# Will this change to a Trainium2 kernel pass its check?

The kernel runs 3 model parts in a row (pythia, gemma, granited) on the 8 cores of one Trainium2 chip. It is written with Tile and Bass and kept as a source tree under src/, which a build step joins into one file. The check builds it, runs it in the instruction-level simulator with the race detector on, and compares the outputs with a reference. The source before the change passes.

## The change

~~~diff
--- a/src/common/exchange.py
+++ b/src/common/exchange.py
@@ -77,10 +77,10 @@
                 self.cc.wait_inc(recv, arrivals(rank), acquire=[out])
         (end,) = ends
         self.exchange.sent.append((self, sent, end, source, key))
-    def to_pair(self, halves, mine):
+    def to_pair(self, halves, mine, key=None):
         self.send(lambda rank: [
             (peer, halves[:, rank % 2], mine) for peer in (rank & ~1, rank | 1)
-        ], DMA_ENGINES // 2, halves, mine, lambda rank: DMA_ENGINES)
+        ], DMA_ENGINES // 2, halves, mine, lambda rank: DMA_ENGINES, key)
     def take_own(self, out, source, parts, parts_of, key=None):
         self.send(lambda rank: [(rank, *part) for part in parts_of(rank)], 1, out, source, lambda rank: parts, key)
     def behind_arrival(self, reader):
--- a/src/gemma/layer.py
+++ b/src/gemma/layer.py
@@ -1,6 +1,7 @@
-from src.common.names import BF16, F32
+from src.common.names import BF16, F32, P
 from src.common.program import Layer
 from src.common.rows import RowLayout
+from src.gemma.config import NCH, TC
 from src.gemma.loads import all_loads
 from src.gemma.plan import SCRATCH, WINDOWS
 from src.gemma.tables import build_mask
@@ -28,5 +29,9 @@
     def build_early(self):
         self.open_window("pair")
         build_mask(self)
+        for name in ("ss_x", "r_x"):
+            self.t[name] = self.shelf("tables").tile(name, [P, NCH], F32)
         self.layout = RowLayout(self.nc, self.shelf("sums"), self.shelf("tables"), self.ident)
+    def place_tail(self):
+        self.tile("kv_mine", [P, NCH, 2, TC], BF16, "kv_mine")
 
--- a/src/gemma/plan.py
+++ b/src/gemma/plan.py
@@ -8,9 +8,9 @@
     "w_q": area(106.5, 9, "p_out", "g_k"),
     "w_o": area(115.5, 9, "p_out", "g_mid"),
     "rotary": area(124.5, 2, "p_out", "g_mid"),
-    "gain_row": area(152.5, 4.5, "p_out", "g_attn"),
+    "gain_row": area(152.5, 4.5, "p_out", "p_outb"),
     "gain_a": area(157, 4.5, "p_out", "g_k"),
-    "kv_all": area(161.5, 4, "p_out", "g_o"),
+    "kv_all": area(161.5, 4, "p_out", "g_mid"),
     "mask": area(165.5, 0.75, "p_out", "g_o"),
     "tables": area(166.25, 3.25, "p_out", "g_last"),
     "x_rows": area(169.5, 2.25, "p_out", "g_last"),
@@ -22,32 +22,32 @@
     "xT": area(57.5, 13.5, "g_attn", "g_k"),
     "qT": area(71, 2, "g_attn", "g_o"),
     "kT": area(73, 2, "g_attn", "g_o"),
-    "kv_mine": area(75, 2, "g_attn", "g_o"),
+    "kv_mine": area(55.5, 2, "p_tail", "g_o"),
     "h2T0": area(127.5, 4.5, "g_attn", "g_last"),
-    "h2T": area(132, 13.5, "g_attn", "r1e"),
+    "h2T": area(132, 13.5, "g_attn", "r1d"),
     "a_work": area(174.5, 14, "g_attn", "g_last"),
-    "q_work": area(193, 4, "g_attn", "g_o"),
-    "junk": area(147.5, 5, "g_attn", "g_j"),
+    "q_work": area(152.5, 4, "p_tail", "g_o"),
+    "junk": area(147.5, 5, "p_tail", "g_k"),
     "xT_first": area(188.5, 4.5, "p_out", "g_attn"),
     "small": area(198.5, 8.25, "g_attn", "r2e"),
     "w_gu1a": area(77.5, 15, "g_j", "r0e"),
     "w_gu1b": area(92.5, 4.5, "g_k", "r0e"),
     "w_gu1c": area(97, 7.5, "g_o", "r0e"),
-    "w_gu2a": area(57.5, 13.5, "g_o", "r1e"),
-    "w_gu2b": area(104.5, 10.5, "g_o", "r1e"),
-    "w_gu2c": area(147.5, 3, "g_o", "r1e"),
+    "w_gu2a": area(57.5, 13.5, "g_o", "r1d"),
+    "w_gu2b": area(104.5, 10.5, "g_o", "r1d"),
+    "w_gu2c": area(147.5, 3, "g_o", "r1d"),
     "act0": area(145.5, 1, "g_mid", "g_last"),
-    "act1": area(145.5, 1.5, "g_rows", "r1e"),
+    "act1": area(145.5, 1.5, "g_rows", "r1d"),
     "hid0": area(54.25, 2.25, "g_mid", "g_d3"),
     "hid1": area(47.5, 6.75, "g_rows", "r2e"),
-    "w_down00": area(150.5, 10.25, "g_o", "g_d0"),
+    "w_down00": area(150.5, 10.25, "g_mid", "g_d0"),
     "w_down01": area(115.5, 10.25, "g_late", "g_d1"),
     "w_down02": area(27, 10.25, "g_late", "g_d2"),
     "w_down03": area(37.25, 10.25, "g_last", "g_d3"),
     "w_down10": area(77.5, 10.25, "r1a", "r2e"),
-    "w_down11": area(57.5, 10.25, "r2a", "r2e"),
-    "w_down12": area(104.5, 10.25, "r2a", "r2e"),
-    "w_down13": area(132, 10.25, "r2a", "r2e"),
+    "w_down11": area(57.5, 10.25, "r1e", "r2e"),
+    "w_down12": area(104.5, 10.25, "r1e", "r2e"),
+    "w_down13": area(132, 10.25, "r1e", "r2e"),
     "recv0": area(188.5, 4.5, "g_last", "r0a"),
     "recv1": area(87.75, 4.5, "r1b", "r2e"),
     "recv2": area(92.25, 4.5, "r1b", "r2e"),
--- a/src/gemma/qkv.py
+++ b/src/gemma/qkv.py
@@ -33,7 +33,7 @@
     L.nc.scalar.activation(L.kv_mine[:, c], L.ps_kv[c][:], ACTF.Copy, scale=L.r_x[:, c : c + 1])
 def step_kvx(L, c):
     halves = L.kv_all[:, c].rearrange("p h m f -> p h (m f)")
-    L.pair.to_pair(halves, L.kv_mine[:, c].rearrange("p m f -> p (m f)"))
+    L.pair.to_pair(halves, L.kv_mine[:, c].rearrange("p m f -> p (m f)"), ("kv", c))
 def rotate(L, c, who, multiply):
     by = []
     for i, tag in enumerate(("by_cos", "by_sin")):
--- a/src/gemma/stage_attention.py
+++ b/src/gemma/stage_attention.py
@@ -16,28 +16,29 @@
     "rb": oproj.step_rb, "x1": oproj.step_x1, "yc": oproj.step_yc, "tz": oproj.step_tz, "rc": oproj.step_rc,
     "rd": oproj.step_rd, "h": oproj.step_h, "th2": oproj.step_th2, "he": oproj.step_he, "hx": oproj.step_hx,
     "w": up.step_w, "u": up.step_u, "g": up.step_g, "gm": up.step_gm,
-    "add_one_to_gains": add_one_to_gains, "take_x_rows": take_x_rows, "rows": lambda L: L.open_window("rows"),
+    "add_one_to_gains": add_one_to_gains, "xr": take_x_rows, "rows": lambda L: L.open_window("rows"),
 }
 STEPS = """
-sq0 rs0 rp0 kve0 kvx0 tx10 sq1 tx11 xe10 xe11 tx12 rs1
-xe12 rp1 k1 q0 v1 rq0 qa1 kve1 rk0 kvx1 take_x_rows rows sq2 tx20 tx21 xe20 tx22 enter_j q1 xe22 xe21 tq0 tk0 qe0 qa2 ke0
-rq1 s0 k2 th0 mm0 ex0 tx30 sq3 v2 pn0 rs2 xe30 rp2 tp0 tx31 q2 xe31 pe0 rs3 rk1 kve2 a0 tx32
-kvx2 me0 tq1 o00 qe1 o01 od00 o02 oc01 o03 od02 tk1 oc03 o04 ke1 o05 xe32 px00 rp3 o06 oc05 s1
-od06 o07 th1 od04 k3 oc07 mm1 px01 enter_k ex1 v3 pn1 rq2 qa3 kve3 kvx3 add_one_to_gains rk2 tq2 tp1 q3 pe1 qe2 tk2 a1
-ke2 rq3 me1 enter_o s2 o10 th2 o11 ap0 oc11 mm2 od10 ex2 tq3 o12 o13 ya0 od12 qe3 pn2 ts0 oc13 yg0 o14
-o15 ra0 tp2 rk3 rb0 oc15 o16 o17 warm5 px10 oc17 x10 pe2 tk3 od14 yc0 a2 od16 me2 tz0 ke3 px11 o20 rc0
-s3 rd0 od20 o21 o22 h0 oc21 o23 th3 o24 th20 mm3 o25 warm4 he0 od24 ex3 hx0 pn3 tp3 o26 pe3 od26 oc23
-o27 oc25 a3 oc27 warm4 ap1 me3 px21 o30 ya1 o31 oc31 ts1 o32 ra1 yg1 o33 rb1 od22 oc33 x11 px20 o34
-o35 od30 yc1 od32 tz1 px30 enter_mid w0 load_third rc1 rd1 h1 g0 oc35 th21 u0 he1 hx1 gm0 o36 od36 ap2 ya2 ts2 o37 ra2
-w1 rb2 oc37 od34 yg2 px31 x12 yc2 tz2 enter_late g1 u1 rc2 rd2 h2 gm1 w2 th22 g2 he2 hx2 u2 gm2 w3 g3 u3 gm3
-w4 g4 ap3 enter_last ya3 u4 gm4 ts3 ra3 yg3 rb3 x13 w5 g5 yc3 tz3 u5 gm5 rc3 rd3 h3 w6 g6 th23 he3 hx3 open_end u6 gm6
-early w7 g7 u7 gm7 w8 g8 u8 gm8
+rows tq0 qe0 rk0 tx10 xe10 tk0 ke0 tx11 s0 xe11 th0 tx12 mm0 xe12 ex0 xr0 xr1 xr2 pn0 tp0 pe0 k1 a0 me0
+o00 od00 o01 oc01 o02 od02 o03 oc03 px00 o04 od04 o05 oc05 o06 od06 o07 oc07 px01
+tx20 v1 xe20 kve1 kvx1 tx21 xe21 tx22 xe22 enter_j qa1 rs2 rp2 q1 sq3 rq1 k2 v2 xr3 kve2 kvx2 tx30 xe30 tx31 xe31
+rs3 rp3 rk1 tq1 qe1 tk1 ke1 ap0 ya0 yg0 s1 th1 tx32 xe32 enter_k mm1 ts0 ra0 rb0 ex1 qa2 x10 pn1 yc0 tp1 pe1 tz0
+rc0 rd0 a1 me1 q2 h0 rq2 th20 he0 hx0 add_one_to_gains
+k3 rk2 tk2 ke2 tq2 qe2 o10 od10 o11 oc11 s2 th2 o12 od12 o13 oc13 px10 mm2 v3 ex2 kve3 kvx3 o14 od14 o15 oc15 pn2
+o16 od16 o17 oc17 px11 tp2 pe2 qa3 a2 me2 q3 rq3 enter_o o20 od20 o21 oc21 tq3 qe3 o22 od22 o23 oc23 px20 rk3
+o24 od24 o25 oc25 tk3 ke3 o26 od26 o27 oc27 px21 s3 th3 mm3 ex3 pn3
+enter_mid w0 load_third g0 tp3 pe3 u0 gm0 a3 me3 ap1 ya1 yg1 w1 g1 ts1 ra1 rb1 x11 u1 gm1 yc1 tz1 rc1 rd1 h1
+o30 od30 o31 oc31 o32 od32 o33 oc33 px30 th21 he1 hx1 o34 od34 o35 oc35 o36 od36 o37 oc37 px31 w2 g2 u2 gm2
+ap2 ya2 yg2 enter_late ts2 ra2 rb2 x12 w3 g3 yc2 tz2 rc2 rd2 h2 u3 gm3 th22 he2 hx2 w4 g4 u4 gm4 ap3 enter_last ya3 yg3
+ts3 ra3 rb3 x13 w5 g5 yc3 tz3 rc3 rd3 h3 u5 gm5 th23 he3 hx3 open_end w6 g6 u6 gm6 early w7 g7 u7 gm7 w8 g8 u8 gm8
 """
 def enter_j(L):
-    L.exchange.settle_key("x_rows")
+    for c in range(3):
+        L.exchange.settle_key(("x_rows", c))
     L.arena.enter("g_j")
     L.loads.until("gate_up10")
 def enter_k(L):
+    L.exchange.settle_key(("x_rows", 3))
     L.arena.enter("g_k")
     L.loads.until("gate_up11")
 def enter_o(L):
@@ -50,6 +51,8 @@
     for key in ("gate_up22", "w_down00"):
         L.loads.until(key)
 def enter_mid(L):
+    for c in range(NCH):
+        L.exchange.settle_key(("kv", c))
     L.arena.enter("g_mid")
     L.hid = {0: L.place("hid0", [P, MJ, 1, TC], BF16)}
 def enter_late(L):
@@ -68,11 +71,11 @@
 def first_steps(L, y0):
     L.x = y0
     step = lambda do: lambda *numbers: do(L, *numbers)
-    return {name: step(TABLE[name]) for name in ("tx", "xe", "k", "v", "qa")}
+    steps = {name: step(TABLE[name]) for name in "tx xe sq rs rp k v kve kvx qa q rq".split()}
+    return {**steps, "exp": lambda: L.nc.scalar.preload_act_table_set("exp_and_others")}
 def run(L, others):
     alloc_rows(L)
     L.qT = L.place("qT", [P, 2, NCH, TC], BF16)
     L.kT = L.place("kT", [P, 2, NCH, TC], BF16)
-    L.kv_mine = L.place("kv_mine", [P, NCH, 2, TC], BF16)
     run_script(STEPS, {**TABLE, **others, "open_end": open_first}, L, nc=L.nc)
 
--- a/src/gemma/tables.py
+++ b/src/gemma/tables.py
@@ -14,15 +14,12 @@
     L.gain_a = L.place("gain_a", [P, KD, TC], BF16)
     L.nc.vector.tensor_scalar(L.gain_a[:], raw[:].unsqueeze(2).to_broadcast([P, KD, TC]), 1.0, None, ALU.add)
 def alloc_rows(L):
-    L.ss_x = L.small("ss_x", [P, NCH], F32)
-    L.r_x = L.small("r_x", [P, NCH], F32)
     L.gains = L.small("gains", [P, 3, DS], F32)
     L.x1 = L.small("x1", [P, NCH, DS], F32)
 def add_one_to_gains(L):
     L.nc.gpsimd.tensor_scalar(L.gains[:], L.gains_raw[:], 1.0, None, ALU.add)
-def take_x_rows(L):
-    for c in range(NCH):
-        L.x.own_rows(L.pair, L.x_rows[:, c, :], c, DS, "x_rows")
+def take_x_rows(L, c):
+    L.x.own_rows(L.pair, L.x_rows[:, c, :], c, DS, ("x_rows", c))
 def rotary(L, i, c):
     return L.rotary[0][:, i, 0, :] if c == 0 else L.rotary[1][:, i, c - 1, :]
 
--- a/src/granited/stage_decoder.py
+++ b/src/granited/stage_decoder.py
@@ -14,13 +14,13 @@
 )
 ORDERS = (
     "kv q score r0b open0 L2 soft V20 turn mix r0c L1 tanh V21 M2 U30 U31 G3 V30 input out "
-    "r0d L9 V31 M3 U40 U41 G4 V40 V41 M4 gate_up silu r0e L5 U50 U51 G5 V50 V51 M5 down send ahead "
-    "next0 next1 next2 next3 U60",
-    "r1a L5 kv q score r1b W1 L3 O soft V60 turn mix r1c L2 tanh U61 G6 V61 M6 U70 U71 G7 out r1d L2 V70 V71 M7 U80 U81 G8 "
-    "gate_up silu r1e L4 V80 V81 M8 D10 D11 X10 down send ahead next0 next1 next2 next3 D20 D21 X20 D30 D31 X30",
-    "r2a open1 W1 L1 kv q score r2b W1 L1 soft D12 turn mix tanh D13 X11 D22 D23 X21 D32 D33 X31 r2c W1 L5 out "
-    "D14 D15 X12 D24 D25 X22 D34 D35 X32 D16 D17 X13 D26 D27 X23 r2d gate_up silu D36 D37 X33 S1 N1 F1 S2 N2 F2 "
-    "r2e down last S3 N3 F3 stores_behind Y1 Y2 Y3",
+    "r0d L9 V31 M3 U40 U41 G4 V40 V41 M4 gate_up silu r0e L5 U50 U51 G5 V50 V51 M5 U60 U61 G6 down send ahead "
+    "next0 next1 next2 next3 V60 V61 M6",
+    "r1a L5 kv q score r1b W1 L3 O soft U70 turn mix r1c L2 tanh U71 G7 V70 V71 M7 out r1d L2 U80 U81 G8 V80 V81 M8 "
+    "gate_up silu r1e L4 W1 D10 D11 X10 D20 D21 X20 D30 D31 X30 down send ahead next0 next1 next2 next3",
+    "r2a open1 W1 L1 kv q score r2b W1 L1 soft D12 turn mix tanh D13 X11 D22 D23 X21 D32 D33 X31 r2c L5 out "
+    "D14 D15 X12 D24 D25 X22 D34 D35 X32 r2d gate_up silu D16 D17 X13 D26 D27 X23 D36 D37 X33 S1 N1 F1 "
+    "r2e down last S2 N2 F2 S3 N3 F3 stores_behind Y1 Y2 Y3",
 )
 def begin(L, y):
     L.nc.scalar.preload_act_table_set(LN_EXP)
--- a/src/pythia/plan.py
+++ b/src/pythia/plan.py
@@ -18,16 +18,16 @@
     "mixt": area(185, 3, "p_attn", "p_outb"),
     "mix": area(188, 1.25, "p_attn", "p_up"),
     "tables": area(189.25, 3.75, "p_norm", "p_up"),
-    "small": area(193, 13.75, "p_norm", "p_outb"),
+    "small": area(193, 13.75, "p_norm", "p_tail"),
     "w_down0": area(0, 25, "p_up", "p_out"),
     "w_o0": area(25, 7.5, "p_up", "p_out"),
     "w_down1": area(32.5, 25, "p_up", "p_outb"),
     "w_o1": area(127.5, 7.5, "p_up", "p_outb"),
     "hid": area(142.5, 10, "p_up", "p_outb"),
-    "xbs": area(135, 5, "p_out", "p_outb"),
-    "xs": area(140, 2.5, "p_out", "p_outb"),
-    "got": area(57.5, 20, "p_out", "p_outb"),
-    "part": area(174.5, 7.5, "p_out", "p_outb"),
+    "xbs": area(135, 5, "p_out", "p_tail"),
+    "xs": area(140, 2.5, "p_out", "p_tail"),
+    "got": area(57.5, 20, "p_out", "p_tail"),
+    "part": area(174.5, 7.5, "p_out", "p_tail"),
     "warming": banks(7, 1, "p_norm"),
     "vectors": banks(0, 1, "p_norm"),
     "angles": banks(4, 1, "p_norm"),
@@ -38,7 +38,7 @@
     "scores": banks(0, 8, "p_attn", "p_up"),
     "mixed": banks(0, 3, "p_attn", "p_up"),
     "up": banks(0, 2, "p_up"),
-    "summed": banks(0, 8, "p_out", "p_outb"),
+    "summed": banks(0, 8, "p_out", "p_tail"),
 }
 SCORES, MIXED = (0, 1, 4, 4), (0, 0, 2, 2)
 SPLIT = D // 2
--- a/src/pythia/stage_out.py
+++ b/src/pythia/stage_out.py
@@ -7,7 +7,7 @@
 from src.pythia.plan import REGIONS, SPLIT
 SCRIPT = (
     "m0 s0 m1 s1 r0 g0 gain m2 s2 r1 g1 early m3 half s3 r2 g2 m4 load s4 r3 g3 m5 load s5 r4 g4 m6 s6 r5 g5 m7 s7 m8 s8 m9 s9 r6 g6 "
-    "tx00 tx01 xe00 xe01 tx02 xe02 k0 v0 qa0 r7 g7 r8 r9 g9"
+    "tail tx00 tx01 xe00 xe01 sq0 tx02 xe02 rs0 rp0 k0 v0 kve0 kvx0 sq1 exp qa0 q0 sq2 r7 g7 rq0 rs1 rp1 r8 r9 g9"
 )
 def load_residual(L):
     nc, ins = L.nc, L.ins
--- a/src/schedule.py
+++ b/src/schedule.py
@@ -10,7 +10,7 @@
 from src.pythia import stage_norm as pythia_norm
 from src.pythia import stage_out as pythia_out
 from src.pythia.plan import WINDOWS
-STAGES = "p_norm p_attn p_up p_out p_outb g_attn g_j g_k g_o g_mid g_late g_last g_d0 g_d1 g_d2 g_d3 g_rows".split()
+STAGES = "p_norm p_attn p_up p_out p_outb p_tail g_attn g_j g_k g_o g_mid g_late g_last g_d0 g_d1 g_d2 g_d3 g_rows".split()
 STAGES += [f"r{l}{part}" for l in range(3) for part in "abcde"]
 STAGES.insert(STAGES.index("r0b"), "r0s")
 SHARED = {
@@ -22,6 +22,9 @@
 def half(program, gemma):
     program.arena.enter("p_outb")
     gemma.loads.until("gate_up00")
+def tail(program, gemma):
+    program.arena.enter("p_tail")
+    gemma.place_tail()
 def run(program):
     enter = program.arena.enter
     pythia, gemma, granited = Layer(program, "pythia", WINDOWS), Gemma(program), Granited(program)
@@ -37,6 +40,7 @@
     pythia_out.run(pythia, {
         **gemma_attention.first_steps(gemma, pythia.y), "gain": lambda: spread_gain_a(gemma),
         "early": gemma.build_early, "half": lambda: half(program, gemma), "load": lambda: gemma.loads.some(1),
+        "tail": lambda: tail(program, gemma),
     })
     enter("g_attn")
     gemma_attention.run(gemma, {"early": lambda L: granited.load_early()})
~~~

## Review

The diff moves several areas in src/gemma/plan.py and adds a stage p_tail between p_outb and g_attn. From that hunk: what are all the areas, with their first and last stages?

~~~text
$ cat -n src/gemma/plan.py | sed -n '1,80p'
1	from src.common.arena import area, banks
2	from src.common.exchange import Spec
3	from src.common.names import CORES, P
4	from src.gemma.config import DS, NCH, TC
5	AREAS = {
6	    "w_k": area(97.5, 4.5, "p_out", "g_k"),
7	    "w_v": area(102, 4.5, "p_out", "g_k"),
8	    "w_q": area(106.5, 9, "p_out", "g_k"),
9	    "w_o": area(115.5, 9, "p_out", "g_mid"),
10	    "rotary": area(124.5, 2, "p_out", "g_mid"),
11	    "gain_row": area(152.5, 4.5, "p_out", "g_attn"),
12	    "gain_a": area(157, 4.5, "p_out", "g_k"),
13	    "kv_all": area(161.5, 4, "p_out", "g_o"),
14	    "mask": area(165.5, 0.75, "p_out", "g_o"),
15	    "tables": area(166.25, 3.25, "p_out", "g_last"),
16	    "x_rows": area(169.5, 2.25, "p_out", "g_last"),
17	    "sums": area(171.75, 2.75, "p_out", "r2e"),
18	    "w_gu0a": area(0, 9, "p_outb", "r0c"),
19	    "w_gu0b": area(9, 9, "p_outb", "r0c"),
20	    "w_gu0c": area(18, 9, "p_outb", "r0c"),
21	    "part_o": area(45, 9, "g_attn", "g_late"),
22	    "xT": area(57.5, 13.5, "g_attn", "g_k"),
23	    "qT": area(71, 2, "g_attn", "g_o"),
24	    "kT": area(73, 2, "g_attn", "g_o"),
25	    "kv_mine": area(75, 2, "g_attn", "g_o"),
26	    "h2T0": area(127.5, 4.5, "g_attn", "g_last"),
27	    "h2T": area(132, 13.5, "g_attn", "r1e"),
28	    "a_work": area(174.5, 14, "g_attn", "g_last"),
29	    "q_work": area(193, 4, "g_attn", "g_o"),
30	    "junk": area(147.5, 5, "g_attn", "g_j"),
31	    "xT_first": area(188.5, 4.5, "p_out", "g_attn"),
32	    "small": area(198.5, 8.25, "g_attn", "r2e"),
33	    "w_gu1a": area(77.5, 15, "g_j", "r0e"),
34	    "w_gu1b": area(92.5, 4.5, "g_k", "r0e"),
35	    "w_gu1c": area(97, 7.5, "g_o", "r0e"),
36	    "w_gu2a": area(57.5, 13.5, "g_o", "r1e"),
37	    "w_gu2b": area(104.5, 10.5, "g_o", "r1e"),
38	    "w_gu2c": area(147.5, 3, "g_o", "r1e"),
39	    "act0": area(145.5, 1, "g_mid", "g_last"),
40	    "act1": area(145.5, 1.5, "g_rows", "r1e"),
41	    "hid0": area(54.25, 2.25, "g_mid", "g_d3"),
42	    "hid1": area(47.5, 6.75, "g_rows", "r2e"),
43	    "w_down00": area(150.5, 10.25, "g_o", "g_d0"),
44	    "w_down01": area(115.5, 10.25, "g_late", "g_d1"),
45	    "w_down02": area(27, 10.25, "g_late", "g_d2"),
46	    "w_down03": area(37.25, 10.25, "g_last", "g_d3"),
47	    "w_down10": area(77.5, 10.25, "r1a", "r2e"),
48	    "w_down11": area(57.5, 10.25, "r2a", "r2e"),
49	    "w_down12": area(104.5, 10.25, "r2a", "r2e"),
50	    "w_down13": area(132, 10.25, "r2a", "r2e"),
51	    "recv0": area(188.5, 4.5, "g_last", "r0a"),
52	    "recv1": area(87.75, 4.5, "r1b", "r2e"),
53	    "recv2": area(92.25, 4.5, "r1b", "r2e"),
54	    "recv3": area(96.75, 4.5, "r1b", "r2e"),
55	    "part0": area(193, 4.5, "g_d0", "r0a"),
56	    "part1": area(193, 4.5, "r1e", "r2e"),
57	    "o_mine": area(174.5, 2.25, "g_d0", "r2e"),
58	    "work": area(176.75, 3.5, "g_d0", "r2e"),
59	    "rows1": area(43, 4.5, "r2a", "r2e"),
60	    "rows2": area(161.5, 4.5, "r2a", "r2e"),
61	    "rows3": area(188.5, 4.5, "r2a", "r2e"),
62	    "acc": banks(0, 4, "p_out", "g_last"),
63	    "turned": banks(4, 2, "p_out", "g_last"),
64	    "short": banks(6, 2, "p_out", "g_last"),
65	    "acc_beside": banks(0, 2, "g_d0", "r2e"),
66	    "turned_beside": banks(2, 1, "g_d0", "r2e"),
67	    "short_beside": banks(3, 1, "g_d0", "r2e"),
68	}
69	for c in range(NCH):
70	    AREAS[f"recv_o{c}"] = area(27 + 4.5 * c, 4.5, "g_attn", "g_mid" if c < NCH - 1 else "g_late")
71	GATE_UP = (
72	    ((0, 6, "w_gu0a"), (6, 12, "w_gu0b"), (12, 18, "w_gu0c")),
73	    ((0, 10, "w_gu1a"), (10, 13, "w_gu1b"), (13, 18, "w_gu1c")),
74	    ((0, 9, "w_gu2a"), (9, 16, "w_gu2b"), (16, 18, "w_gu2c")),
75	)
76	SCRATCH = {
77	    "junk": {"junk": 1}, "q_work": {"by_cos": 1, "by_sin": 1, "rotated": 4},
78	    "a_work": {
79	        "s": 2, "prob": 2, "probT": 2, "mix_mine": 2, "yg": 2, "junk_y": 1, "h2": 1, "h2_left": 1, "x1t": 3,
80	        "neg_max": 3, "sums": 3, "inv": 3, "st": 4, "su": 4, "r1": 4, "r2": 4,
~~~

The plan lists the areas by offset, length, first stage and last stage; whether the last stage is inclusive was not shown. Candidate hazards: kv_mine at 55.5 beside w_down1 and hid0, q_work under w_down00, and the reordered px, ap, he and hx steps; the diff names he and hx as oproj functions. From those names: what do the oproj steps read, write and wait for?

~~~text
$ cat -n src/gemma/oproj.py | sed -n '1,80p'
1	from src.common.exchange import GATHER
2	from src.common.names import ALU, BF16, CORES, F32, P
3	from src.common.norms import inverse_root_pool, mean_plus_eps, square_sum
4	from src.common.pe import accumulate, product, transposes
5	from src.common.rows import ROWS
6	from src.gemma.config import D, DS, EPS
7	def step_o(L, c, b):
8	    ps = L.ps_y[c, b] = L.acc([P, DS])
9	    accumulate(L.nc, ps[:], [
10	        (L.mix_mine[c][:, half, :], L.w_o[half][:, b * DS : (b + 1) * DS]) for half in range(2)
11	    ])
12	def o_part(L, c):
13	    if c not in L.part_o:
14	        L.exchange.settle_key(("part_o", c - 2))
15	        L.part_o[c] = L.place("part_o", [P, CORES, DS], BF16, bufs=2)
16	    return L.part_o[c]
17	def step_od(L, c, b):
18	    L.nc.vector.tensor_copy(o_part(L, c)[:, b, :], L.ps_y[c, b][:])
19	def step_oc(L, c, b):
20	    L.nc.scalar.copy(o_part(L, c)[:, b, :], L.ps_y[c, b][:])
21	def step_px(L, c, half):
22	    blocks = slice(4 * half, 4 * half + 4)
23	    L.layout.scatter(L.rows, L.t[f"recv_o{c}"][:, blocks, :], L.part_o[c][:, blocks, :], ("part_o", c))
24	def row_sum(L, sums):
25	    total = L.turned([P, 1], F32)
26	    L.layout.row_sums(total, sums)
27	    return total
28	def row_mean(L, r, total):
29	    mean_plus_eps(L.nc, r[:], total[:], D, EPS)
30	def power(L, r):
31	    inverse_root_pool(L.nc, r[:], r[:], L.consts.columns[-0.5][:])
32	def step_ap(L, c):
33	    L.ps_sum[c] = L.short([P, DS])
34	    L.layout.add_parts(L.ps_sum[c], L.t[f"recv_o{c}"])
35	def step_ya(L, c):
36	    L.st_mine[0, c] = L.scratch("st", [P, 1], F32)
37	    junk = L.scratch("junk_y", [P, DS], BF16)
38	    square_sum(L.nc, junk[:], L.ps_sum[c][:], L.st_mine[0, c][:])
39	def step_yg(L, c):
40	    L.yg[c] = L.scratch("yg", [P, DS], F32)
41	    L.nc.vector.tensor_tensor(L.yg[c][:], L.ps_sum[c][:], L.gains[:, 0, :], ALU.mult)
42	def step_ts(L, c):
43	    L.total[0, c] = row_sum(L, L.st_mine[0, c])
44	def step_ra(L, c):
45	    L.r1[c] = L.scratch("r1", [P, 1], F32)
46	    row_mean(L, L.r1[c], L.total[0, c])
47	def step_rb(L, c):
48	    power(L, L.r1[c])
49	def step_x1(L, c):
50	    L.nc.vector.scalar_tensor_tensor(
51	        L.x1[:, c, :], L.yg[c][:], L.r1[c][:], L.x_rows[:, c, :], ALU.mult, ALU.add
52	    )
53	def step_yc(L, c):
54	    L.st_mine[1, c] = L.scratch("su", [P, 1], F32)
55	    junk = L.scratch("junk_y", [P, DS], BF16)
56	    square_sum(L.nc, junk[:], L.x1[:, c, :], L.st_mine[1, c][:])
57	def step_tz(L, c):
58	    L.total[1, c] = row_sum(L, L.st_mine[1, c])
59	def step_rc(L, c):
60	    L.r2[c] = L.scratch("r2", [P, 1], F32)
61	    row_mean(L, L.r2[c], L.total[1, c])
62	def step_rd(L, c):
63	    power(L, L.r2[c])
64	def step_h(L, c):
65	    L.h2[c] = L.scratch("h2", [P, DS], BF16)
66	    L.nc.vector.scalar_tensor_tensor(
67	        L.h2[c][:], L.x1[:, c, :], L.r2[c][:], L.gains[:, 1, :], ALU.mult, ALU.mult
68	    )
69	    L.h2_left[c] = L.scratch("h2_left", [P, 2, CORES, ROWS], BF16)
70	    left = L.h2[c][:, 2 * P :].rearrange("p (m o f) -> p m o f", m=2, o=1)
71	    own = L.layout.own_block[:].rearrange("p (m b f) -> p m b f", m=1, f=1)
72	    shape = [P, 2, CORES, ROWS]
73	    L.nc.vector.tensor_tensor(
74	        L.h2_left[c][:], left.to_broadcast(shape), own.to_broadcast(shape), ALU.mult
75	    )
76	def step_th2(L, c):
77	    tp = L.ps_h[c] = L.turned([P, 2, P])
78	    transposes(L.nc, [(tp[:, j, :], L.h2[c][:, j * P : (j + 1) * P]) for j in range(2)], L.ident[:])
79	    left = L.ps_left[c] = L.short([P, 2, ROWS])
80	    for m in range(2):
~~~

The diff gives to_pair a key and settles it in enter_mid, and xr now sends one chunk per key. From the hunk in src/common/exchange.py: how are sends counted, settled and waited for?

~~~text
$ cat -n src/common/exchange.py | sed -n '1,80p'
1	from typing import NamedTuple
2	import concourse.bass as bass
3	from concourse.libnrt import PhysicalAddress, get_dma_mask_from_physical, logical_to_physical_core_id
4	from src.common.names import CORES, ENG, GROUP
5	from src.common.order import no_dep
6	GATHER = "R p f -> S p R f"
7	SCATTER = "R p S f -> S p R f"
8	RING = 64
9	IN_FLIGHT = 6
10	DMA_ENGINES = 16
11	class Spec(NamedTuple):
12	    buffers: dict
13	    arrivals: int
14	    counted: bool = False
15	    @property
16	    def slots(self):
17	        return self.arrivals + (IN_FLIGHT if self.counted else 0)
18	class Exchange:
19	    def __init__(self, tc):
20	        self.tc, self.nc = tc, tc.nc
21	        self.sent = []
22	        self.seen = []
23	        self.windows = 0
24	    def open(self, name, buffers, slots, counted=False):
25	        self.windows += 1
26	        return Window(self, name, buffers, slots, counted)
27	    def settle(self, left=0):
28	        while len(self.sent) > left:
29	            self.wait_sent(0)
30	    def settle_key(self, key):
31	        for i in reversed(range(len(self.sent))):
32	            if self.sent[i][4] == key:
33	                self.wait_sent(i)
34	    def wait_sent(self, i):
35	        window, slot, n, source, _ = self.sent.pop(i)
36	        window.cc.wait_inc(slot, n, acquire_for_writing=[source], block_collective=True)
37	        window.free_sent.append(slot)
38	class Window:
39	    def __init__(self, exchange, name, buffers, slots, counted):
40	        self.exchange, self.counted = exchange, counted
41	        every = [b[:] for b in buffers]
42	        sems = RING if exchange.windows == 1 else slots
43	        with exchange.tc.collective(replica_groups=GROUP, sems=sems, shared_outs=every, stream=name) as cc:
44	            cc.wait_entry_barrier(synchronizes=every)
45	        self.cc, self.free, self.free_sent = cc, list(cc.sems)[-slots:], []
46	    def slot(self):
47	        return self.free.pop(0)
48	    def sent_slot(self):
49	        if not self.counted:
50	            return None
51	        self.exchange.settle(IN_FLIGHT - 1)
52	        return self.free_sent.pop() if self.free_sent else self.slot()
53	    def gather(self, out, in_, pattern, key=None, **sizes):
54	        self._broadcast("repeat", out, in_, pattern, key, sizes)
55	    def scatter(self, out, in_, pattern, key=None, **sizes):
56	        self._broadcast("rearrange", out, in_, pattern, key, sizes)
57	    def _broadcast(self, form, out, in_, pattern, key, sizes):
58	        sent, recv = self.sent_slot(), self.slot()
59	        inc = self.cc.remote_dma_broadcast_einops(
60	            out, in_, remote_sem=recv, local_sem=sent, sizes=sizes or None, **{form: pattern}
61	        )
62	        self.exchange.seen.append(self.cc.wait_inc(recv, inc, acquire=[out]).ins)
63	        if self.counted:
64	            n = self.exchange.nc.gpsimd.remote_dma_broadcast_local_sem_inc
65	            self.exchange.sent.append((self, sent, n, in_, key))
66	        else:
67	            self.exchange.seen.append(self.cc.last_trigger.ins)
68	    def send(self, moves_of, engines, out, source, arrivals, key=None):
69	        sent, recv = self.sent_slot(), self.slot()
70	        ends = set()
71	        for arm in self.exchange.tc.SwitchCoreId([ENG.Pool], n=128):
72	            rank = arm.logical % CORES
73	            moves = moves_of(rank)
74	            self.cc.remote_dma_fused(transfers_to(arm, moves, recv.sem, engines), local_sem=sent)
75	            ends.add(len(moves) * engines)
76	            if arrivals(rank):
77	                self.cc.wait_inc(recv, arrivals(rank), acquire=[out])
78	        (end,) = ends
79	        self.exchange.sent.append((self, sent, end, source, key))
80	    def to_pair(self, halves, mine):
~~~

Lines 39-41 and 66-67 of src/gemma/oproj.py show yg and h reading L.gains. The new STEPS put yg0, h0 and he0 ahead of add_one_to_gains, which stood before yg0. This is the first hazard. Who else writes or reads gains, and where is run_script defined?

~~~text
$ grep -rnE 'gains|def run_script|run_script\(|preload_act_table_set|warm' src
src/pythia/plan.py:31:    "warming": banks(7, 1, "p_norm"),
src/pythia/stage_attention.py:26:    run_script(BESIDE_QKV, {**TABLE, "n": mlp_norm}, L, bulk=qkv_woven(L))
src/pythia/stage_attention.py:31:    run_script(BESIDE_UP, TABLE, L, bulk=up_woven(L))
src/pythia/stage_norm.py:24:    bank = L.bank("warming")
src/pythia/stage_norm.py:25:    L.warm_up = lambda n: L.consts.warm_up(bank, n)
src/pythia/stage_norm.py:26:    L.warm_up(10)
src/pythia/stage_norm.py:83:    run_script(ORDER, {
src/pythia/stage_norm.py:86:        "t": lambda i, part: turn(L, i, part), "w": lambda n: L.warm_up(n), "vec": lambda: turn_norm_vectors(L),
src/gemma/layer.py:27:        self.loads.until("gains")
src/gemma/tables.py:19:    L.gains = L.small("gains", [P, 3, DS], F32)
src/gemma/tables.py:21:def add_one_to_gains(L):
src/gemma/tables.py:22:    L.nc.gpsimd.tensor_scalar(L.gains[:], L.gains_raw[:], 1.0, None, ALU.add)
src/gemma/stage_attention.py:7:from src.gemma.tables import add_one_to_gains, alloc_rows, take_x_rows
src/gemma/stage_attention.py:19:    "add_one_to_gains": add_one_to_gains, "take_x_rows": take_x_rows, "rows": lambda L: L.open_window("rows"),
src/gemma/stage_attention.py:26:od06 o07 th1 od04 k3 oc07 mm1 px01 enter_k ex1 v3 pn1 rq2 qa3 kve3 kvx3 add_one_to_gains rk2 tq2 tp1 q3 pe1 qe2 tk2 a1
src/gemma/stage_attention.py:28:o15 ra0 tp2 rk3 rb0 oc15 o16 o17 warm5 px10 oc17 x10 pe2 tk3 od14 yc0 a2 od16 me2 tz0 ke3 px11 o20 rc0
src/gemma/stage_attention.py:29:s3 rd0 od20 o21 o22 h0 oc21 o23 th3 o24 th20 mm3 o25 warm4 he0 od24 ex3 hx0 pn3 tp3 o26 pe3 od26 oc23
src/gemma/stage_attention.py:30:o27 oc25 a3 oc27 warm4 ap1 me3 px21 o30 ya1 o31 oc31 ts1 o32 ra1 yg1 o33 rb1 od22 oc33 x11 px20 o34
src/gemma/stage_attention.py:65:    "warm": lambda L, n: L.consts.warm_up(L.acc([P, 512]), n), "enter_j": enter_j, "enter_k": enter_k, "enter_o": enter_o, "enter_mid": enter_mid, "load_third": load_third, "enter_late": enter_late,
src/gemma/stage_attention.py:77:    run_script(STEPS, {**TABLE, **others, "open_end": open_first}, L, nc=L.nc)
src/gemma/loads.py:9:def gains(L):
src/gemma/loads.py:10:    L.gains_raw = L.shelf("tables").tile("gains_raw", [P, 3, DS], BF16)
src/gemma/loads.py:12:    return Load("gains", L.gains_raw, [
src/gemma/loads.py:13:        (L.gains_raw[:, i, :], L.ins[name][:].rearrange("(b o f) -> b o f", b=CORES, o=1).to_broadcast(rows))
src/gemma/loads.py:66:    yield gains(L)
src/gemma/stage_down.py:31:    nc.vector.tensor_tensor(L.y2[c][:], L.ps_y2[c][:], L.gains[:, 2, :], ALU.mult)
src/gemma/oproj.py:41:    L.nc.vector.tensor_tensor(L.yg[c][:], L.ps_sum[c][:], L.gains[:, 0, :], ALU.mult)
src/gemma/oproj.py:67:        L.h2[c][:], L.x1[:, c, :], L.r2[c][:], L.gains[:, 1, :], ALU.mult, ALU.mult
src/common/order.py:3:def run_script(script, table, *args, bulk=iter(()), nc=None):
src/common/consts.py:19:    def warm_up(self, bank, n):
src/common/columns.py:21:        run_script(script, {
src/granited/tables.py:37:        self.gains = take("gains", [128, 2, LAYERS, 16], BF16)
src/granited/tables.py:39:            L.stream.load(nc.scalar, self.gains[:, which], L.ins[name].rearrange("l (q j) -> q l j", q=128))
src/granited/plan.py:14:    "warming": banks(0, 1, "r1a", "r2e"),
src/granited/stage_decoder.py:26:    L.nc.scalar.preload_act_table_set(LN_EXP)
src/granited/stage_decoder.py:41:    L.nc.scalar.preload_act_table_set(LN_EXP)
src/granited/stage_decoder.py:47:        run_script(order, {
src/granited/stage_decoder.py:53:            "w": lambda *digits: L.consts.warm_up(L.bank("warming"), int("".join(map(str, digits)))),
src/granited/stage_decoder.py:58:            "tanh": lambda: L.nc.scalar.preload_act_table_set(TANH), "input": lambda: L.residual.load(L.tables.x_own),
src/granited/residual.py:32:    gain = L.tables.gains[:, which, l, :].unsqueeze(2).to_broadcast([128, 16, B])
~~~

Old order had add_one_to_gains ahead of yg0; whether reading a tile with no writer stops the build or only the simulator is open. What in lib does Tile say or do about reads of unwritten or uninitialised tiles?

~~~text
$ grep -rnE '[Uu]ninit|never written|unwritten|before (it is |being )?written|not been written|no writer|without.*writ|[Rr]ead before' lib/concourse
(library or docs, not printed)
~~~

The search of src/ showed that src/gemma/tables.py:22 is the writer of L.gains, and lib/concourse/bass_interp_rust.pyi:453-464 says that, with check_uninitialized_reads at its default of True, a read of unwritten bytes raises. Line 3 of src/common/order.py defines run_script: does it emit steps in the order written, so that yg0 truly precedes the write?

~~~text
$ cat -n src/common/order.py | sed -n '1,50p'
1	from contextlib import nullcontext
2	from concourse import mybir
3	def run_script(script, table, *args, bulk=iter(()), nc=None):
4	    for word in script.split():
5	        if word.isdigit():
6	            for _ in range(int(word)):
7	                next(bulk, None)
8	            continue
9	        cut = next(n for n in (len(word) - 1, len(word) - 2, len(word)) if word[:n] in table)
10	        name, digits = word[:cut], word[cut:]
11	        numbers = [int(digits)] if digits.startswith("-") else map(int, digits)
12	        with nc.named_scope(word) if nc else nullcontext():
13	            table[name](*args, *numbers)
14	    for _ in bulk:
15	        pass
16	def no_dep(tc, later, earlier, why):
17	    tc.declare_no_dep(later, earlier, reason=why)
18	def behind(tc, later, earlier, why):
19	    tc.add_manual_dep(
20	        later, earlier.name, mybir.DependencyInfo(mybir.DependencyClass.Sync, mybir.DependencyReason.DATA), reason=why
21	    )
22	def see_all(tc, engine, done):
23	    nop = engine.nop()
24	    for ins in done:
25	        behind(tc, nop.ins, ins, "wait here, not at the exit")
~~~

The next hazard is a build failure ahead of any simulation, from areas that now meet. The plan imports area from src/common/arena.py: is the last stage inclusive, and what checks or waits occur when a stage is entered or a tile placed?

~~~text
$ cat -n src/common/arena.py | sed -n '1,80p'
1	from itertools import combinations
2	from typing import NamedTuple
3	import concourse.bass as bass
4	from src.common.names import F32, P, size_of
5	KB = 1024
6	SBUF_BYTES = 831 * 256
7	BANK = 2048
8	PSUM_BYTES = 8 * BANK
9	DMA_ALIGN = 256
10	class Area(NamedTuple):
11	    start: int
12	    size: int
13	    first: str
14	    last: str
15	    banks: bool = False
16	    def meets(self, other):
17	        return self.start < other.start + other.size and other.start < self.start + self.size
18	def area(start_kb, size_kb, first, last=None):
19	    return Area(int(start_kb * KB), int(size_kb * KB), first, last or first)
20	def banks(start, count, first, last=None):
21	    return Area(start * BANK, count * BANK, first, last or first, banks=True)
22	class Arena:
23	    def __init__(self, tc, stages, plans):
24	        self.tc, self.order = tc, {stage: n for n, stage in enumerate(stages)}
25	        self.areas = {(owner, name): a for owner, plan in plans.items() for name, a in plan.items()}
26	        self.now, self.stage = 0, stages[0]
27	        self.check()
28	    def check(self):
29	        for who, a in self.areas.items():
30	            assert a.start + a.size <= (PSUM_BYTES if a.banks else SBUF_BYTES), f"area {who} ends too high"
31	        sbuf = {who: a for who, a in self.areas.items() if not a.banks}
32	        for (x, a), (y, b) in combinations(sbuf.items(), 2):
33	            together = self.order[a.first] <= self.order[b.last] and self.order[b.first] <= self.order[a.last]
34	            assert not (together and a.meets(b)), (
35	                f"areas {x} and {y} are live together and share bytes; free then: "
36	                + str(self.free(max(a.first, b.first, key=self.order.get)))
37	            )
38	    def free(self, stage):
39	        n, at, gaps = self.order[stage], 0, []
40	        live = [a for a in self.areas.values() if not a.banks and self.order[a.first] <= n <= self.order[a.last]]
41	        for a in sorted(live) + [Area(SBUF_BYTES, 0, stage, stage)]:
42	            if a.start > at:
43	                gaps.append((at / KB, (a.start - at) / KB))
44	            at = max(at, a.start + a.size)
45	        return gaps
46	    def __enter__(self):
47	        self._sb = self.tc.tile_pool(name="arena", bufs=1)
48	        self._ps = self.tc.tile_pool(name="banks", bufs=1, space=bass.MemoryType.PSUM)
49	        self.sb, self.ps = self._sb.__enter__(), self._ps.__enter__()
50	        return self
51	    def __exit__(self, *args):
52	        self._ps.__exit__(*args)
53	        self._sb.__exit__(*args)
54	    def enter(self, stage):
55	        assert self.order[stage] >= self.now, stage
56	        self.now, self.stage = self.order[stage], stage
57	    def tile(self, owner, name, shape, dtype, at, bufs):
58	        a = self.areas[owner, name]
59	        assert self.order[a.first] <= self.now <= self.order[a.last], f"{owner}'s area {name} is not live"
60	        slot = -(-size_of(shape, dtype) // BANK) * BANK if a.banks else size_of(shape, dtype)
61	        assert at + bufs * slot <= a.size, f"{owner}'s area {name} is too small"
62	        place = f"{owner}_{name}_{at}"
63	        pool = self.ps if a.banks else self.sb
64	        return pool.tile(list(shape), dtype, name=place, tag=place, bufs=bufs, offset=a.start + at)
65	class Places:
66	    def __init__(self, arena, owner):
67	        self.arena, self.owner, self.shelves = arena, owner, {}
68	    def place(self, area, shape, dtype, at=0, bufs=1):
69	        assert at % 32 == 0, (area, at)
70	        return self.arena.tile(self.owner, area, shape, dtype, at, bufs)
71	    def bank(self, area, shape=(P, 512), dtype=F32, n=0):
72	        return self.arena.tile(self.owner, area, shape, dtype, n * BANK, 1)
73	    def ring(self, area, shape, dtype=F32):
74	        return self.arena.tile(self.owner, area, shape, dtype, 0, self.arena.areas[self.owner, area].size // BANK)
75	    def shelf(self, area):
76	        if area not in self.shelves:
77	            self.shelves[area] = Shelf(self, area)
78	        return self.shelves[area]
79	class Shelf:
80	    def __init__(self, places, area):
~~~

The diff moves w_down00 to start at g_mid, and a loop in src/gemma/stage_attention.py loads until w_down00. From that hunk: what do enter_o, enter_mid and load_third do in detail, and is w_down00 placed before its stage?

~~~text
$ cat -n src/gemma/stage_attention.py | sed -n '1,78p'
1	from src.common.names import BF16, P
2	from src.common.order import run_script
3	from src.gemma import attention, oproj, qkv
4	from src.gemma import stage_up as up
5	from src.gemma.config import MJ, NCH, TC
6	from src.gemma.stage_down import open_first
7	from src.gemma.tables import add_one_to_gains, alloc_rows, take_x_rows
8	TABLE = {
9	    "sq": qkv.step_sq, "rs": qkv.step_rs, "rp": qkv.step_rp, "tx": qkv.step_tx, "xe": qkv.step_xe, "k": qkv.step_k,
10	    "v": qkv.step_v, "kve": qkv.step_kve, "kvx": qkv.step_kvx, "rk": qkv.step_rk, "qa": qkv.step_qa,
11	    "q": qkv.step_q, "rq": qkv.step_rq, "tk": qkv.step_tk, "tq": qkv.step_tq, "ke": qkv.step_ke, "qe": qkv.step_qe,
12	    "s": attention.step_s, "th": attention.step_th, "mm": attention.step_mm, "ex": attention.step_ex,
13	    "pn": attention.step_pn, "tp": attention.step_tp, "pe": attention.step_pe, "a": attention.step_a,
14	    "me": attention.step_me, "o": oproj.step_o, "od": oproj.step_od, "oc": oproj.step_oc, "px": oproj.step_px,
15	    "ap": oproj.step_ap, "ya": oproj.step_ya, "yg": oproj.step_yg, "ts": oproj.step_ts, "ra": oproj.step_ra,
16	    "rb": oproj.step_rb, "x1": oproj.step_x1, "yc": oproj.step_yc, "tz": oproj.step_tz, "rc": oproj.step_rc,
17	    "rd": oproj.step_rd, "h": oproj.step_h, "th2": oproj.step_th2, "he": oproj.step_he, "hx": oproj.step_hx,
18	    "w": up.step_w, "u": up.step_u, "g": up.step_g, "gm": up.step_gm,
19	    "add_one_to_gains": add_one_to_gains, "take_x_rows": take_x_rows, "rows": lambda L: L.open_window("rows"),
20	}
21	STEPS = """
22	sq0 rs0 rp0 kve0 kvx0 tx10 sq1 tx11 xe10 xe11 tx12 rs1
23	xe12 rp1 k1 q0 v1 rq0 qa1 kve1 rk0 kvx1 take_x_rows rows sq2 tx20 tx21 xe20 tx22 enter_j q1 xe22 xe21 tq0 tk0 qe0 qa2 ke0
24	rq1 s0 k2 th0 mm0 ex0 tx30 sq3 v2 pn0 rs2 xe30 rp2 tp0 tx31 q2 xe31 pe0 rs3 rk1 kve2 a0 tx32
25	kvx2 me0 tq1 o00 qe1 o01 od00 o02 oc01 o03 od02 tk1 oc03 o04 ke1 o05 xe32 px00 rp3 o06 oc05 s1
26	od06 o07 th1 od04 k3 oc07 mm1 px01 enter_k ex1 v3 pn1 rq2 qa3 kve3 kvx3 add_one_to_gains rk2 tq2 tp1 q3 pe1 qe2 tk2 a1
27	ke2 rq3 me1 enter_o s2 o10 th2 o11 ap0 oc11 mm2 od10 ex2 tq3 o12 o13 ya0 od12 qe3 pn2 ts0 oc13 yg0 o14
28	o15 ra0 tp2 rk3 rb0 oc15 o16 o17 warm5 px10 oc17 x10 pe2 tk3 od14 yc0 a2 od16 me2 tz0 ke3 px11 o20 rc0
29	s3 rd0 od20 o21 o22 h0 oc21 o23 th3 o24 th20 mm3 o25 warm4 he0 od24 ex3 hx0 pn3 tp3 o26 pe3 od26 oc23
30	o27 oc25 a3 oc27 warm4 ap1 me3 px21 o30 ya1 o31 oc31 ts1 o32 ra1 yg1 o33 rb1 od22 oc33 x11 px20 o34
31	o35 od30 yc1 od32 tz1 px30 enter_mid w0 load_third rc1 rd1 h1 g0 oc35 th21 u0 he1 hx1 gm0 o36 od36 ap2 ya2 ts2 o37 ra2
32	w1 rb2 oc37 od34 yg2 px31 x12 yc2 tz2 enter_late g1 u1 rc2 rd2 h2 gm1 w2 th22 g2 he2 hx2 u2 gm2 w3 g3 u3 gm3
33	w4 g4 ap3 enter_last ya3 u4 gm4 ts3 ra3 yg3 rb3 x13 w5 g5 yc3 tz3 u5 gm5 rc3 rd3 h3 w6 g6 th23 he3 hx3 open_end u6 gm6
34	early w7 g7 u7 gm7 w8 g8 u8 gm8
35	"""
36	def enter_j(L):
37	    L.exchange.settle_key("x_rows")
38	    L.arena.enter("g_j")
39	    L.loads.until("gate_up10")
40	def enter_k(L):
41	    L.arena.enter("g_k")
42	    L.loads.until("gate_up11")
43	def enter_o(L):
44	    L.arena.enter("g_o")
45	    for key in ("gate_up12", "gate_up20"):
46	        L.loads.until(key)
47	def load_third(L):
48	    section = L.loads.until("gate_up21")
49	    L.stream.hold_section(section, L.h2_arrived, "leave the DMA engines to the exchanges of the first chunk")
50	    for key in ("gate_up22", "w_down00"):
51	        L.loads.until(key)
52	def enter_mid(L):
53	    L.arena.enter("g_mid")
54	    L.hid = {0: L.place("hid0", [P, MJ, 1, TC], BF16)}
55	def enter_late(L):
56	    L.arena.enter("g_late")
57	    for key in ("w_down01", "w_down02"):
58	        L.loads.until(key)
59	def enter_last(L):
60	    for c in (2, 3):
61	        L.exchange.settle_key(("part_o", c))
62	    L.arena.enter("g_last")
63	    L.loads.until("w_down03")
64	TABLE.update({
65	    "warm": lambda L, n: L.consts.warm_up(L.acc([P, 512]), n), "enter_j": enter_j, "enter_k": enter_k, "enter_o": enter_o, "enter_mid": enter_mid, "load_third": load_third, "enter_late": enter_late,
66	    "enter_last": enter_last,
67	})
68	def first_steps(L, y0):
69	    L.x = y0
70	    step = lambda do: lambda *numbers: do(L, *numbers)
71	    return {name: step(TABLE[name]) for name in ("tx", "xe", "k", "v", "qa")}
72	def run(L, others):
73	    alloc_rows(L)
74	    L.qT = L.place("qT", [P, 2, NCH, TC], BF16)
75	    L.kT = L.place("kT", [P, 2, NCH, TC], BF16)
76	    L.kv_mine = L.place("kv_mine", [P, NCH, 2, TC], BF16)
77	    run_script(STEPS, {**TABLE, **others, "open_end": open_first}, L, nc=L.nc)
~~~

Line 66 of src/gemma/loads.py yields the gains load, and enter_o calls loads.until. In which order do the loads come, and where does each take its memory?

~~~text
$ cat -n src/gemma/loads.py | sed -n '1,80p'
1	from src.common.names import BF16, CORES, P
2	from src.common.stream import Load
3	from src.common.weights import Weight, by_partition, stacked
4	from src.gemma.config import D, DS, HD, JG, KD, MJ, NCH, NG, TC
5	from src.gemma.plan import GATE_UP
6	def gain_row(L):
7	    L.gain_row = L.place("gain_row", [1, D], BF16)
8	    return Load("gain_row", L.gain_row, [(L.gain_row[:], L.ins["g_a"][:].unsqueeze(0))])
9	def gains(L):
10	    L.gains_raw = L.shelf("tables").tile("gains_raw", [P, 3, DS], BF16)
11	    rows = [CORES, P // CORES, DS]
12	    return Load("gains", L.gains_raw, [
13	        (L.gains_raw[:, i, :], L.ins[name][:].rearrange("(b o f) -> b o f", b=CORES, o=1).to_broadcast(rows))
14	        for i, name in enumerate(("g_a2", "g_m", "g_m2"))
15	    ])
16	def rotary_tables(L, c):
17	    n, chunks = (1, slice(0, 1)) if c == 0 else (NCH - 1, slice(1, NCH))
18	    table = L.place("rotary", [P, 2, n, P], BF16, c * 512)
19	    L.rotary.append(table)
20	    return Load(f"rotary{c}", table, [
21	        (table[:, i], L.ins[name][:, :].rearrange("(c t) e -> t c e", t=TC)[:, chunks])
22	        for i, name in enumerate(("cos", "sin"))
23	    ])
24	def gate_up(L, g, n, per, pace):
25	    cols = JG * P
26	    first, end, where = GATE_UP[g][n]
27	    w = L.place(where, [P, end - first, 2, cols], BF16)
28	    L.w_gu.setdefault(g, {}).update((k, (w, k - first)) for k in range(first, end))
29	    srcs = [
30	        L.ins[name][:, g * cols : (g + 1) * cols].rearrange("(r f) c -> r f c", r=CORES)
31	        for name in ("w_gate", "w_up")
32	    ]
33	    moves = []
34	    for j in range(2):
35	        ks = [k for k in range(first, min(end, 2 * CORES)) if k % 2 == j]
36	        for part in (ks[i : i + per] for i in range(0, len(ks), per)):
37	            moves += [
38	                (
39	                    w[:, part[0] - first : part[-1] - first + 1 : 2, m, :],
40	                    src[part[0] // 2 : part[-1] // 2 + 1, j * P : (j + 1) * P, :].rearrange("r p c -> p r c"),
41	                )
42	                for m, src in enumerate(srcs)
43	            ]
44	    for k in range(max(first, 2 * CORES), end):
45	        left = 2 * P + 16 * (k % 2)
46	        moves += [(w[:, k - first, m, :], src[:, left : left + 16, :]) for m, src in enumerate(srcs)]
47	    return Load(f"gate_up{g}{n}", w, moves, pace)
48	def w_down(L, late, n):
49	    w = L.w_down[late, n] = L.place(f"w_down{late}{n}", [P, MJ, 2 * DS], BF16)
50	    src = L.ins["w_down"][:, :].rearrange("(g p i) c -> g p i c", g=NG, i=JG)
51	    return Load(f"w_down{late}{n}", w, [
52	        (w[:, JG * g : JG * (g + 1), :], src[g][:, :, 2 * DS * n : 2 * DS * (n + 1)]) for g in range(NG)
53	    ], pace=6)
54	def all_loads(L):
55	    yield gain_row(L)
56	    L.w_k, L.w_v = (Weight(L, name, P, ((0, KD),)) for name in ("w_k", "w_v"))
57	    L.w_q = Weight(L, "w_q", HD, ((0, KD // 2), (KD // 2, KD)))
58	    L.w_o = Weight(L, "w_o", D, ((0, 1), (1, 2)))
59	    yield L.w_k.load(by_partition(L.ins["w_k"]))
60	    yield L.w_v.load(by_partition(L.ins["w_v"]))
61	    yield rotary_tables(L, 0)
62	    for half in range(2):
63	        yield L.w_q.load(by_partition(L.ins["w_q"]), half)
64	    yield rotary_tables(L, 1)
65	    yield L.w_o.load(stacked(L.ins["w_o"]))
66	    yield gains(L)
67	    for g, tiles in enumerate(GATE_UP):
68	        for n in range(len(tiles)):
69	            yield gate_up(L, g, n, per=(1, 5, 2)[g], pace=6)
70	    for late in range(2):
71	        for n in range(CORES // 2):
72	            yield w_down(L, late, n)
~~~

Lines 4 to 13 of src/common/order.py run the words in order, so yg0 is emitted before the gains write; src/common/arena.py:33 makes the last stage inclusive, and src/gemma/stage_attention.py:47-51 shows w_down00 loaded by load_third after enter_mid. Next, from the reordered k, v and q words: which PSUM rings do they hold?

~~~text
$ cat -n src/gemma/qkv.py | sed -n '1,75p'
1	from src.common.attention import rotate as turn
2	from src.common.names import ACTF, ALU, BF16, F32, P
3	from src.common.norms import inverse_root_pool, mean_plus_eps, square_sum
4	from src.common.pe import accumulate, transposes
5	from src.gemma.config import D, EPS, KD, TC
6	from src.gemma.tables import rotary
7	def step_sq(L, c):
8	    junk = L.scratch("junk", [P, D], BF16)
9	    square_sum(L.nc, junk[:], L.x.tiles[c][:, 0:D], L.ss_x[:, c : c + 1])
10	def step_rs(L, c):
11	    mean_plus_eps(L.nc, L.r_x[:, c : c + 1], L.ss_x[:, c : c + 1], D, EPS)
12	def step_rp(L, c):
13	    r = L.r_x[:, c : c + 1]
14	    inverse_root_pool(L.nc, r, r, L.consts.columns[-0.5][:])
15	def step_tx(L, c, g):
16	    tp = L.ps_x[c, g] = L.turned([P, 6, TC])
17	    x = L.x.tiles[c][:, 0:D].rearrange("t (p k) -> t k p", k=KD)
18	    transposes(L.nc, [(tp[:, i, :], x[:, 6 * g + i, :]) for i in range(6)], L.ident[:])
19	def step_xe(L, c, g):
20	    if c not in L.xT:
21	        L.xT[c] = L.place("xT", [P, KD, TC], BF16, bufs=3) if c else L.place("xT_first", [P, KD, TC], BF16)
22	    ks = slice(6 * g, 6 * g + 6)
23	    L.nc.vector.tensor_tensor(L.xT[c][:, ks, :], L.ps_x[c, g][:], L.gain_a[:, ks, :], ALU.mult)
24	def project(L, ps, c, w, first=0, end=KD):
25	    pairs = [(L.xT[c][:, k, :], w[k]) for k in range(first, end)]
26	    accumulate(L.nc, ps, pairs, start=(first == 0), stop=(end == KD))
27	def step_k(L, c):
28	    L.ps_kv[c] = L.acc([P, 2, P])
29	    project(L, L.ps_kv[c][:, 0, :], c, L.w_k)
30	def step_v(L, c):
31	    project(L, L.ps_kv[c][:, 1, :], c, L.w_v)
32	def step_kve(L, c):
33	    L.nc.scalar.activation(L.kv_mine[:, c], L.ps_kv[c][:], ACTF.Copy, scale=L.r_x[:, c : c + 1])
34	def step_kvx(L, c):
35	    halves = L.kv_all[:, c].rearrange("p h m f -> p h (m f)")
36	    L.pair.to_pair(halves, L.kv_mine[:, c].rearrange("p m f -> p (m f)"))
37	def rotate(L, c, who, multiply):
38	    by = []
39	    for i, tag in enumerate(("by_cos", "by_sin")):
40	        by.append(L.scratch(tag, [P, 2, P], F32))
41	        multiply(by[i][:], rotary(L, i, c).unsqueeze(1).to_broadcast([P, 2, P]))
42	    rot = L.rotated[who, c] = L.scratch("rotated", [P, 2, P], BF16)
43	    turn(L.nc, *([t[:, half] for half in range(2)] for t in (rot, *by)))
44	def step_rk(L, c):
45	    rotate(L, c, "k", lambda out, table: L.nc.vector.tensor_tensor(
46	        out, L.kv_all[:, c, :, 0, :], table, ALU.mult))
47	def step_qa(L, c):
48	    L.ps_q[c] = L.acc([P, 2, P])
49	    project(L, L.ps_q[c][:], c, L.w_q, end=KD // 2)
50	def step_q(L, c):
51	    project(L, L.ps_q[c][:], c, L.w_q, first=KD // 2)
52	def step_rq(L, c):
53	    rotate(L, c, "q", lambda out, table: L.nc.vector.scalar_tensor_tensor(
54	        out, L.ps_q[c][:], L.r_x[:, c : c + 1], table, ALU.mult, ALU.mult))
55	def transpose_rotated(L, c, who):
56	    tp = L.ps_rot[who, c] = L.turned([P, 2, TC])
57	    transposes(L.nc, [(tp[:, half, :], L.rotated[who, c][:, half, :]) for half in range(2)], L.ident[:])
58	def step_tk(L, c):
59	    transpose_rotated(L, c, "k")
60	def step_tq(L, c):
61	    transpose_rotated(L, c, "q")
62	def step_ke(L, c):
63	    L.nc.vector.tensor_copy(L.kT[:, :, c, :], L.ps_rot["k", c][:])
64	def step_qe(L, c):
65	    L.nc.scalar.copy(L.qT[:, :, c, :], L.ps_rot["q", c][:])
~~~

The change takes ss_x and r_x out of alloc_rows in src/gemma/tables.py and puts them on the tables shelf of 3.25 KB. What does src/gemma/layer.py allocate and load?

~~~text
$ cat -n src/gemma/layer.py | sed -n '1,40p'
1	from src.common.names import BF16, F32
2	from src.common.program import Layer
3	from src.common.rows import RowLayout
4	from src.gemma.loads import all_loads
5	from src.gemma.plan import SCRATCH, WINDOWS
6	from src.gemma.tables import build_mask
7	class Gemma(Layer):
8	    def __init__(self, program):
9	        super().__init__(program, "gemma", WINDOWS)
10	        self.rotary, self.beside = [], ""
11	        for name in (
12	            "xT ps_x ps_kv ps_q rotated ps_rot ps_s s neg_max sums prob ps_p probT ps_o mix_mine ps_y "
13	            "part_o ps_sum yg st_mine total r1 r2 h2 h2_left ps_h ps_left x1t x1t_ready ps_u act w_gu w_down part ps_y2 y2"
14	        ).split():
15	            setattr(self, name, {})
16	    def scratch(self, tag, shape, dtype):
17	        ((area, bufs),) = ((area, tags[tag]) for area, tags in SCRATCH.items() if tag in tags)
18	        return self.shelf(area).tile(tag, shape, dtype, bufs)
19	    def acc(self, shape):
20	        return self.ring("acc" + self.beside, shape, F32)
21	    def turned(self, shape, dtype=BF16):
22	        return self.ring("turned" + self.beside, shape, dtype)
23	    def short(self, shape):
24	        return self.ring("short" + self.beside, shape, F32)
25	    def load_early(self):
26	        self.loads = self.stream.follow("gemma", all_loads(self))
27	        self.loads.until("gains")
28	    def build_early(self):
29	        self.open_window("pair")
30	        build_mask(self)
31	        self.layout = RowLayout(self.nc, self.shelf("sums"), self.shelf("tables"), self.ident)
~~~

The reordered attention words s, th, mm, ex, pn, tp, a and me come from the STEPS hunk. Which PSUM tiles do they take?

~~~text
$ cat -n src/gemma/attention.py | sed -n '1,70p'
1	from src.common.attention import exponentials, inverse_sums
2	from src.common.names import ACTF, ALU, BF16, F32, P
3	from src.common.pe import accumulate, transposes
4	from src.gemma.config import CAP, QSCALE, TC
5	def window(c):
6	    return slice(2 - min(c, 2), 3)
7	def step_s(L, c):
8	    b = window(c)
9	    n = 3 - b.start
10	    ps = L.ps_s[c] = L.short([P, 3, TC])
11	    accumulate(L.nc, ps[:, b, :], [
12	        (L.qT[:, half, c, :], L.kT[:, half, c + 1 - n : c + 1, :]) for half in range(2)
13	    ])
14	def step_th(L, c):
15	    b = window(c)
16	    s = L.s[c] = L.scratch("s", [P, 3, TC], F32)
17	    L.nc.scalar.activation(s[:, b, :], L.ps_s[c][:, b, :], ACTF.Tanh, scale=QSCALE / CAP)
18	def step_mm(L, c):
19	    b = window(c)
20	    s = L.s[c]
21	    neg_max = L.neg_max[c] = L.scratch("neg_max", [P, 1], F32)
22	    L.nc.vector.tensor_tensor_reduce(
23	        out=s[:, b, :], in0=s[:, b, :], in1=L.mask[:, b, :], scale=-CAP, scalar=1e9,
24	        op0=ALU.add, op1=ALU.min, accum_out=neg_max[:],
25	    )
26	def step_ex(L, c):
27	    b = window(c)
28	    prob = L.prob[c] = L.scratch("prob", [P, 3, TC], BF16)
29	    total = L.sums[c] = L.scratch("sums", [P, 1], F32)
30	    exponentials(L.nc, prob[:, b, :], L.s[c][:, b, :], L.neg_max[c][:], total[:], scale=-1.0)
31	def step_pn(L, c):
32	    b = window(c)
33	    prob = L.prob[c]
34	    inv = L.scratch("inv", [P, 1], F32)
35	    inverse_sums(L.nc, inv[:], L.sums[c][:])
36	    L.nc.vector.tensor_scalar(prob[:, b, :], prob[:, b, :], inv[:], None, ALU.mult)
37	def step_tp(L, c):
38	    tp = L.ps_p[c] = L.turned([P, 3, TC])
39	    transposes(L.nc, [(tp[:, b, :], L.prob[c][:, b, :]) for b in range(window(c).start, 3)], L.ident[:])
40	def step_pe(L, c):
41	    b = window(c)
42	    L.probT[c] = L.scratch("probT", [P, 3, TC], BF16)
43	    L.nc.scalar.copy(L.probT[c][:, b, :], L.ps_p[c][:, b, :])
44	def step_a(L, c):
45	    n = 3 - window(c).start
46	    ps = L.ps_o[c] = L.short([P, 2, TC])
47	    for half in range(2):
48	        accumulate(L.nc, ps[:, half, :], [
49	            (L.kv_all[:, c - b, half, 1, :], L.probT[c][:, 2 - b, :]) for b in range(n)
50	        ])
51	def step_me(L, c):
52	    L.mix_mine[c] = L.scratch("mix_mine", [P, 2, TC], BF16)
53	    L.nc.scalar.copy(L.mix_mine[c][:], L.ps_o[c][:])
~~~

The k, v, q and attention lines show kve0 writing kv_mine and kvx0 sending from it, and s, tp and a using short or turned rings; src/gemma/layer.py:24-27 showed the loads, not the ring or tables capacity. The gains order is settled by lines read. Still open: the tables shelf, the kv_mine attribute, PSUM slot waits and granited. Does the check report an unwritten read of gains?

## Verdict

1. The change moves areas, starts more gemma steps under pythia, keys the pair sends and rewrites STEPS.
2. Gains, before: add_one_to_gains (src/gemma/stage_attention.py:26) preceded yg0 (line 27) and h0 (line 29). Its Pool write at src/gemma/tables.py:22 is the one write of the gemma gains tile found by the grep over src/, so the vector reads at src/gemma/oproj.py:41 and 66-67 came after it.
3. Gains, now: yg0, x10, yc0, h0, th20, he0 and hx0 precede add_one_to_gains. run_script (src/common/order.py:4-13) calls words in their written order, so yg0 reads L.gains with no earlier write. The load fills gains_raw, another tile (src/gemma/loads.py:10). The write is emitted after these reads. lib/concourse/bass_interp_rust.pyi:453-464 says that, with check_uninitialized_reads at its default of True, a read of bytes that are unwritten or were last written through another tensor raises.
4. Areas: the last stage is inclusive (src/common/arena.py:33). kv_mine at 55.5 to 57.5 ends at g_o, before hid0 at g_mid. q_work at 152.5 to 156.5 ends at g_o, before w_down00 at g_mid, which load_third loads after enter_mid. These gemma pairs are closed.
5. kv_mine reuse: settle_key in enter_mid waits for the keyed sends (src/common/exchange.py:30-37).
6. Open, weighed lower: capacity of the tables shelf, L.kv_mine as an attribute, PSUM slot waits around k1 and o03, and the granited order.
7. The gains read weighs most and should fire.

Forecast: bad read.

## The check

~~~text
tile_stack_pythia_gemma_granited.py: 50 modules, 2503 lines
E   concourse.bass_interp.WorkerFailure: Worker process crashed during simulation: 4 (exit code 1), 5 (exit code 1), 7 (exit code 1), 8 (exit code 1)
E   Worker 4 raised RuntimeError: Attempt to read data for sbuf tensor gemma_small_0_2521 (id: 202) accessed memory that's potentially conflicting with
E     - pythia_small_4672_1346 (debug: Some(OpDebugInfo(OpDebugInfoData { op_name: None, tensorizer_id: None, filename: Some("tile_stack_pythia_gemma_granited.py"), lineno: Some(85), bass_funcname: Some("common_arena__Arena.tile"), kernel_name: Some("test_tile_stack_pythia_gemma_granited:timed_kernel"), 
E     - pythia_small_5952_2116 (debug: Some(OpDebugInfo(OpDebugInfoData { op_name: None, tensorizer_id: None, filename: Some("tile_stack_pythia_gemma_granited.py"), lineno: Some(85), bass_funcname: Some("common_arena__Arena.tile"), kernel_name: Some("test_tile_stack_pythia_gemma_granited:timed_kernel"), 
E    [len(self.mem_ids) = 534]
E   caused by RuntimeError: in instruction I-4447: OpDebugInfo(OpDebugInfoData { op_name: None, tensorizer_id: None, filename: Some("tile_stack_pythia_gemma_granited.py"), lineno: Some(1254), bass_funcname: Some("gemma_oproj__step_yg"), kernel_name: Some("test_tile_stack_pythia_gemma_granited:timed_kernel/yg0"), 
E   (The other workers' errors are in this exception's `raised`, and on stderr.)
1 failed
~~~

## Finding the cause

The check answered: yg0 (instruction I-4447, step_yg) read gemma_small_0 while bytes conflict with pythia_small tiles, as the gains order foretold. The capacity, attribute and slot doubts did not stop the build. From the scope name yg0 in the message: which lines of the changed STEPS hold it, its neighbours and add_one_to_gains?

~~~text
$ cat -n src/gemma/stage_attention.py | sed -n '19,45p'
19	    "add_one_to_gains": add_one_to_gains, "xr": take_x_rows, "rows": lambda L: L.open_window("rows"),
20	}
21	STEPS = """
22	rows tq0 qe0 rk0 tx10 xe10 tk0 ke0 tx11 s0 xe11 th0 tx12 mm0 xe12 ex0 xr0 xr1 xr2 pn0 tp0 pe0 k1 a0 me0
23	o00 od00 o01 oc01 o02 od02 o03 oc03 px00 o04 od04 o05 oc05 o06 od06 o07 oc07 px01
24	tx20 v1 xe20 kve1 kvx1 tx21 xe21 tx22 xe22 enter_j qa1 rs2 rp2 q1 sq3 rq1 k2 v2 xr3 kve2 kvx2 tx30 xe30 tx31 xe31
25	rs3 rp3 rk1 tq1 qe1 tk1 ke1 ap0 ya0 yg0 s1 th1 tx32 xe32 enter_k mm1 ts0 ra0 rb0 ex1 qa2 x10 pn1 yc0 tp1 pe1 tz0
26	rc0 rd0 a1 me1 q2 h0 rq2 th20 he0 hx0 add_one_to_gains
27	k3 rk2 tk2 ke2 tq2 qe2 o10 od10 o11 oc11 s2 th2 o12 od12 o13 oc13 px10 mm2 v3 ex2 kve3 kvx3 o14 od14 o15 oc15 pn2
28	o16 od16 o17 oc17 px11 tp2 pe2 qa3 a2 me2 q3 rq3 enter_o o20 od20 o21 oc21 tq3 qe3 o22 od22 o23 oc23 px20 rk3
29	o24 od24 o25 oc25 tk3 ke3 o26 od26 o27 oc27 px21 s3 th3 mm3 ex3 pn3
30	enter_mid w0 load_third g0 tp3 pe3 u0 gm0 a3 me3 ap1 ya1 yg1 w1 g1 ts1 ra1 rb1 x11 u1 gm1 yc1 tz1 rc1 rd1 h1
31	o30 od30 o31 oc31 o32 od32 o33 oc33 px30 th21 he1 hx1 o34 od34 o35 oc35 o36 od36 o37 oc37 px31 w2 g2 u2 gm2
32	ap2 ya2 yg2 enter_late ts2 ra2 rb2 x12 w3 g3 yc2 tz2 rc2 rd2 h2 u3 gm3 th22 he2 hx2 w4 g4 u4 gm4 ap3 enter_last ya3 yg3
33	ts3 ra3 rb3 x13 w5 g5 yc3 tz3 rc3 rd3 h3 u5 gm5 th23 he3 hx3 open_end w6 g6 u6 gm6 early w7 g7 u7 gm7 w8 g8 u8 gm8
34	"""
35	def enter_j(L):
36	    for c in range(3):
37	        L.exchange.settle_key(("x_rows", c))
38	    L.arena.enter("g_j")
39	    L.loads.until("gate_up10")
40	def enter_k(L):
41	    L.exchange.settle_key(("x_rows", 3))
42	    L.arena.enter("g_k")
43	    L.loads.until("gate_up11")
44	def enter_o(L):
45	    L.arena.enter("g_o")
~~~

Lines 25 and 26 of src/gemma/stage_attention.py answered: yg0 stands on line 25, h0 and add_one_to_gains on line 26, in that order. The lines read leave the tables shelf capacity unmeasured, yet the build ran. Does the kernel pass once add_one_to_gains stands ahead of ap0, ya0 and yg0?

The message names instruction I-4447 in step_yg, scope yg0, reading gemma_small_0 while the bytes may still belong to pythia_small_4672 and pythia_small_5952. src/gemma/oproj.py:41 reads L.gains[:, 0, :] on the vector engine. L.gains is allocated by L.small in alloc_rows of src/gemma/tables.py and written by add_one_to_gains there on gpsimd. src/gemma/plan.py puts small at 198.5 KB, inside the range 193 to 206.75 KB of the pythia small area, so the bytes last carried pythia data. run_script keeps the order of the words. The change put yg0 on line 25 and h0 on line 26 of src/gemma/stage_attention.py, both ahead of add_one_to_gains at the end of line 26. The write therefore comes after its first readers. Before the change it stood ahead of both.

~~~diff
--- a/src/gemma/stage_attention.py
+++ b/src/gemma/stage_attention.py
@@ -22,8 +22,8 @@
 rows tq0 qe0 rk0 tx10 xe10 tk0 ke0 tx11 s0 xe11 th0 tx12 mm0 xe12 ex0 xr0 xr1 xr2 pn0 tp0 pe0 k1 a0 me0
 o00 od00 o01 oc01 o02 od02 o03 oc03 px00 o04 od04 o05 oc05 o06 od06 o07 oc07 px01
 tx20 v1 xe20 kve1 kvx1 tx21 xe21 tx22 xe22 enter_j qa1 rs2 rp2 q1 sq3 rq1 k2 v2 xr3 kve2 kvx2 tx30 xe30 tx31 xe31
-rs3 rp3 rk1 tq1 qe1 tk1 ke1 ap0 ya0 yg0 s1 th1 tx32 xe32 enter_k mm1 ts0 ra0 rb0 ex1 qa2 x10 pn1 yc0 tp1 pe1 tz0
-rc0 rd0 a1 me1 q2 h0 rq2 th20 he0 hx0 add_one_to_gains
+add_one_to_gains rs3 rp3 rk1 tq1 qe1 tk1 ke1 ap0 ya0 yg0 s1 th1 tx32 xe32 enter_k mm1 ts0 ra0 rb0 ex1 qa2 x10 pn1 yc0 tp1 pe1 tz0
+rc0 rd0 a1 me1 q2 h0 rq2 th20 he0 hx0
 k3 rk2 tk2 ke2 tq2 qe2 o10 od10 o11 oc11 s2 th2 o12 od12 o13 oc13 px10 mm2 v3 ex2 kve3 kvx3 o14 od14 o15 oc15 pn2
 o16 od16 o17 oc17 px11 tp2 pe2 qa3 a2 me2 q3 rq3 enter_o o20 od20 o21 oc21 tq3 qe3 o22 od22 o23 oc23 px20 rk3
 o24 od24 o25 oc25 tk3 ke3 o26 od26 o27 oc27 px21 s3 th3 mm3 ex3 pn3
~~~

The read in yg0 now follows the gpsimd write of gains, so the message about gemma_small_0 should go and the check will likely pass. The remaining risk is a later fault that the first failure hid, such as in the granited order or in the moved areas.

~~~text
tile_stack_pythia_gemma_granited.py: 50 modules, 2503 lines
Relative error of output 0 in the simulator: 3.907e-03
Relative error of output 1 in the simulator: 6.517e-03
Relative error of output 2 in the simulator: 7.707e-03
1 passed
~~~

## Why

The rewritten STEPS in src/gemma/stage_attention.py put yg0 and h0 ahead of add_one_to_gains. step_yg in src/gemma/oproj.py reads L.gains[:, 0, :], and step_h reads L.gains[:, 1, :]; add_one_to_gains in src/gemma/tables.py writes that tile, and run_script keeps the order of the words. In the run of the changed kernel, worker 4 failed in scope yg0 reading gemma_small_0, with two pythia_small tiles named as potentially conflicting. The message names yg0; no run isolates the later read in h0. Moving add_one_to_gains to the start of the line that holds yg0, the one edit made, let the check pass.

To carry away: with add_one_to_gains after yg0 the check failed on that read, while the source before the change and the version that passed both have it ahead of yg0 and h0.

Read before the verdict: src/gemma/plan.py:1-80, src/gemma/oproj.py:1-80, src/common/exchange.py:1-80, src/common/order.py:1-50, src/common/arena.py:1-80, src/gemma/stage_attention.py:1-78, src/gemma/loads.py:1-80, src/gemma/qkv.py:1-75, src/gemma/layer.py:1-40, src/gemma/attention.py:1-70.
